# Will this change to a Trainium2 kernel pass its check?

The kernel runs 3 model parts in a row (gptneo, difft, gpt2xl) on the 8 cores of one Trainium2 chip. It is written with Tile and Bass and kept as a source tree under src/, which a build step joins into one file. The check builds it, runs it in the instruction-level simulator with the race detector on, and compares the outputs with a reference. The source before the change passes.

## The change

~~~diff
--- a/src/common/consts.py
+++ b/src/common/consts.py
@@ -3,7 +3,7 @@
 from src.common.stream import Load, landed
 from src.loads import J
 NEG = -1e30
-IDENT, MASK_D, MASK_F, SEL16, ROT, SELX, SEL6, SUM, HSEL, HALF, COLS = 0, 128, 256, 384, 400, 496, 544, 552, 808, 810, 812
+IDENT, MASK_D, MASK_F, SEL16, ROT, SELX, SEL6, SUM, HSEL, COLS = 0, 128, 256, 384, 400, 496, 544, 552, 808, 810
 def table():
     t = np.zeros((128, COLS), np.float32)
     i, j = np.arange(128)[:, None], np.arange(128)[None, :]
@@ -18,7 +18,6 @@
     for half in range(2):
         t[:, SUM + 128 * half : SUM + 128 * half + 128] = (i % 64 == j % 64) & (j // 64 == half)
         t[:, HSEL + half] = np.arange(128) // 64 == half
-        t[:, HALF + half] = np.arange(128) % 32 // 16 == half
     return t
 def loads(k):
     t = k.nc.inline_tensor(table(), name="cst_table")
@@ -41,7 +40,7 @@
     pool.tensor_copy(out=m.cb[:, :MASK_D], in_=m.cst[:, :MASK_D]).then_inc(s.cst_p, 1)
     k.pe.wait_ge(s.cst_p, 1)
     landed(pool, k, J["cst_m"])
-    for out, col, n in ((m.cb[:, MASK_D:], MASK_D, COLS - MASK_D), (m.ident[:], IDENT, 128), (m.hsel[:], HSEL, 2), (m.half[:], HALF, 2)):
+    for out, col, n in ((m.cb[:, MASK_D:], MASK_D, COLS - MASK_D), (m.ident[:], IDENT, 128), (m.hsel[:], HSEL, 2)):
         last = pool.tensor_copy(out=out, in_=m.cst[:, col : col + n])
     last.then_inc(s.cst_p, 1)
 def first(k, at, n):
--- a/src/gpt2xl/attn.py
+++ b/src/gpt2xl/attn.py
@@ -1,47 +1,42 @@
 from src.common.ctx import ACT, ALU, AX, BF16, G
 from src.common.stream import landed
-from src.gpt2xl.config import B, E, H, HP
-from src.gpt2xl.config import PAIRS as J2
-from src.gpt2xl.config import SCALE
+from src.gpt2xl.config import B, E, H, HP, R, SCALE, T
 from src.gpt2xl.keys import SLOTS
 from src.loads import J
-def quadrants():
-    return [(slice(64 * u + 32 * hp, 64 * u + 32 * hp + 32), u, hp) for u in range(2) for hp in range(HP)]
+def quadrants(k):
+    act, dve = (k.act, k.act.copy, k.s.xa_a), (k.dve, k.dve.tensor_copy, k.s.xa_v)
+    return [(slice(T * h, T * h + T), h, *(act, dve)[h // 2]) for h in range(H)]
 def scores(k, at, n):
-    m, s, pe, act, dve = k.m, k.s, k.pe, k.act, k.dve
+    m, s, pe, dve = k.m, k.s, k.pe, k.dve
     dve.memset(m.ptd[:], 0.0).then_inc(s.xa_v, 1)
     pe.wait_ge(s.q_v, 6)
     for u in (at["keys", SLOTS - 2], at["keys", SLOTS - 1]):
         pe.wait_ge(s.gfree[u % G], u // G + 1)
-    for i in range(4 * J2):
-        out = k.bank[4 + i // 32][:, i % 32 * 16 : i % 32 * 16 + 16]
-        last = pe.matmul(out, m.x_k[:, i, :], m.qd[:, i // 4 * 2 : i // 4 * 2 + 2, :, :], start=True, stop=True)
+    for i in range(2 * B):
+        out = k.psum[:, 4 * 512 + i * 8 : 4 * 512 + i * 8 + 8]
+        last = pe.matmul(out, m.x_k[:, i, :], m.qd[:, i // 2].rearrange("p h r -> p (h r)"), start=True, stop=True)
     last.then_inc(s.xa_pe, 1)
-    all_ = k.psum[:, 4 * 512 : 7 * 512].rearrange("p (i u h r) -> p i u h r", u=2, h=H, r=2)
+    all_ = k.psum[:, 4 * 512 : 4 * 512 + 16 * B].rearrange("p (i h r) -> p h i r", h=H, r=2)
     kept = m.x_s[:].rearrange("p (i r) -> p i r", r=2)
-    act.wait_ge(s.xa_pe, 1)
-    for q, u, hp in quadrants():
-        act.activation(out=kept[q], in_=all_[q, :, u, 2 * hp, :], func=ACT.Identity, scale=m.half[q, 0:1]).then_inc(s.xa_a, 1)
-    for i, (q, u, hp) in enumerate(quadrants()):
-        dve.wait_ge(s.xa_a, i + 1)
-        last = dve.scalar_tensor_tensor(out=kept[q], in0=all_[q, :, u, 2 * hp + 1, :], scalar=m.half[q, 1:2], in1=kept[q], op0=ALU.mult, op1=ALU.add)
-    last.then_inc(s.xa_v, 1)
+    for q, h, eng, copy, sem in quadrants(k):
+        eng.wait_ge(s.xa_pe, 1)
+        last = copy(out=kept[q], in_=all_[q, h])
+        if h % 2:
+            last.then_inc(sem, 1)
 def rows(k, at, n):
     m, s, pe = k.m, k.s, k.pe
+    pe.wait_ge(s.xa_a, 1)
     pe.wait_ge(s.xa_v, 2)
-    rows = m.x_s[:].rearrange("p (j r) -> p r j", r=8)
-    for r in range(8):
-        pe.transpose(k.bank[4 + r // 4][:J2, r % 4 * 128 : r % 4 * 128 + 128], rows[:, r, :], m.ident[:])
-    for u in range(2):
-        for hp in range(HP):
-            col = (u * HP + hp) * 2
-            last = pe.matmul(k.bank[6][:J2, col : col + 2], m.kd[:, hp, u::2], m.hsel[:], start=True, stop=True)
+    kept = m.x_s[:].rearrange("p (b r) -> p r b", r=R)
+    for r in range(R):
+        pe.transpose(k.bank[6][:B, r * 128 : r * 128 + 128], kept[:, r, :], m.ident[:])
+    for hp in range(HP):
+        last = pe.matmul(k.bank[4][:B, 2 * hp : 2 * hp + 2], m.kd[:, hp, :], m.hsel[:], start=True, stop=True)
     last.then_inc(s.xa_pe, 1)
 def softmax(k, at, n):
     m, s, act, dve = k.m, k.s, k.act, k.dve
-    W = 2 * H
-    past = k.psum[:J2, 4 * 512 : 6 * 512].rearrange("j (r g t) -> j g r t", r=8, g=W)
-    me = k.bank[6][:J2, :W]
+    past = k.bank[6][:B, :].rearrange("b (r h t) -> b h r t", r=R, h=H)
+    me = k.bank[4][:B, :H]
     dve.wait_ge(s.xa_pe, 2)
     dve.tensor_reduce(out=m.x_mx[:], in_=past, axis=AX.XY, op=ALU.max).then_inc(s.xa_v, 1)
     dve.wait_ge(s.xa_v, 3)
@@ -51,69 +46,55 @@
     dve.wait_ge(s.xa_v, 5)
     dve.scalar_tensor_tensor(out=m.x_t[:], in0=me, scalar=SCALE, in1=m.x_nm[:], op0=ALU.mult, op1=ALU.add).then_inc(s.xa_v, 1)
     act.wait_ge(s.xa_v, 5)
-    for g in range(W):
+    for h in range(H):
         last = act.activation(
-            out=m.x_p[:, :, g, :], in_=past[:, g], func=ACT.Exp, scale=SCALE, bias=m.x_nm[:, g : g + 1], accum_out=m.x_r[:, g : g + 1]
+            out=m.x_p[:, :, h, :], in_=past[:, h], func=ACT.Exp, scale=SCALE, bias=m.x_nm[:, h : h + 1], accum_out=m.x_r[:, h : h + 1]
         )
     last.then_inc(s.xa_a, 1)
     act.wait_ge(s.xa_v, 6)
     act.activation(out=m.x_es[:], in_=m.x_t[:], func=ACT.Exp).then_inc(s.xa_a, 1)
-    dve.wait_ge(s.xa_a, 6)
+    dve.wait_ge(s.xa_a, 3)
     dve.tensor_tensor(out=m.x_den[:], in0=m.x_r[:], in1=m.x_es[:], op=ALU.add).then_inc(s.xa_v, 1)
     dve.wait_ge(s.xa_v, 7)
     dve.reciprocal(out=m.x_ri[:], in_=m.x_den[:]).then_inc(s.xa_v, 1)
     dve.wait_ge(s.xa_v, 8)
-    ri = m.x_ri[:].unsqueeze(1).unsqueeze(3).to_broadcast([J2, 8, W, 16])
+    ri = m.x_ri[:].unsqueeze(1).unsqueeze(3).to_broadcast([B, R, H, T])
     dve.tensor_tensor(out=m.x_p[:], in0=m.x_p[:], in1=ri, op=ALU.mult).then_inc(s.xa_v, 1)
     dve.tensor_tensor(out=m.x_psf[:], in0=m.x_es[:], in1=m.x_ri[:], op=ALU.mult).then_inc(s.xa_v, 1)
     dve.wait_ge(s.xa_v, 10)
-    dve.tensor_copy(out=m.x_psx[:], in_=m.x_psf[:].unsqueeze(2).to_broadcast([J2, W, E])).then_inc(s.xa_v, 1)
+    dve.tensor_copy(out=m.x_psx[:], in_=m.x_psf[:].unsqueeze(2).to_broadcast([B, H, E])).then_inc(s.xa_v, 1)
 def spread(k, at, n):
-    m, s, pe, act, dve = k.m, k.s, k.pe, k.act, k.dve
-    pT = k.bank[6][:].bitcast(BF16)
-    me = pT[:, 8 * J2 : 12 * J2].rearrange("p (g u j) -> p g j u", g=HP, u=2)
+    m, s, pe, dve = k.m, k.s, k.pe, k.dve
+    pT, me = k.bank[5][:].bitcast(BF16), k.bank[6][:].bitcast(BF16)
     pe.wait_ge(s.xa_v, 9)
-    for r in range(8):
-        pe.transpose(pT[:, r * J2 : r * J2 + J2], m.x_p[:, r].rearrange("j g t -> j (g t)"), m.identb[:J2, :J2])
+    for r in range(R):
+        pe.transpose(pT[:, r * B : r * B + B], m.x_p[:, r].rearrange("b h t -> b (h t)"), m.identb[:B, :B])
     pe.wait_ge(s.xa_v, 11)
     for hp in range(HP):
-        for u in range(2):
-            col, g = (8 + hp * 2 + u) * J2, u * H + 2 * hp
-            last = pe.transpose(pT[:, col : col + J2], m.x_psx[:, g : g + 2, :].rearrange("j g e -> j (g e)"), m.identb[:J2, :J2])
+        last = pe.transpose(me[:, hp * B : hp * B + B], m.x_psx[:, 2 * hp : 2 * hp + 2, :].rearrange("b h e -> b (h e)"), m.identb[:B, :B])
     last.then_inc(s.xa_pe, 1)
-    for eng in (act, dve):
+    for q, h, eng, copy, sem in quadrants(k):
         eng.wait_ge(s.xa_pe, 3)
-    for q, u, hp in quadrants():
-        src = pT[q, : 8 * J2].rearrange("p (i r j) -> p j i r", i=4, r=2)
-        for h in range(2):
-            dst = m.ptd[q, :, :, u, :, 2 * hp + h]
-            if u:
-                last = dve.tensor_scalar(out=dst, in0=src, scalar1=m.half[q, h : h + 1], scalar2=None, op0=ALU.mult)
-            else:
-                last = act.activation(out=dst, in_=src, func=ACT.Identity, scale=m.half[q, h : h + 1])
-        if hp:
-            last.then_inc((s.xa_a, s.xa_v)[u], 1)
-    dve.wait_ge(s.xa_a, 7)
-    dve.tensor_tensor(
-        out=m.x_tv[:].rearrange("p g (j u) -> p g j u", u=2), in0=me, in1=m.x_qkv[:, 2 * HP :, :].rearrange("p g (j u) -> p g j u", u=2), op=ALU.mult
-    ).then_inc(s.xa_v, 1)
+        last = copy(out=m.ptd[q, :, :, :, h], in_=pT[q, : R * B].rearrange("p (i r b) -> p b i r", i=2, r=2))
+        if h % 2:
+            last.then_inc(sem, 1)
+    me = me[:, : HP * B].rearrange("p (g b) -> p g b", g=HP)
+    dve.tensor_tensor(out=m.x_tv[:], in0=me, in1=m.x_qkv[:, 2 * HP :, :], op=ALU.mult).then_inc(s.xa_v, 1)
 def mix(k, at, n):
     m, s, pe, act, dve = k.m, k.s, k.pe, k.act, k.dve
-    for u in range(2):
-        landed(pe, k, J[f"x_v{u}"])
-    pe.wait_ge(s.xa_a, 7)
+    pe.wait_ge(s.xa_a, 4)
     pe.wait_ge(s.xa_v, 12)
-    for i in range(4 * J2):
-        out = k.bank[4][:, i // 4 * 16 : i // 4 * 16 + 16]
-        rhs = m.ptd[:, i // 4, i % 4].rearrange("p u r h -> p (u r h)")
-        last = pe.matmul(out, m.x_v[:, i, :], rhs, start=i % 4 == 0, stop=i % 4 == 3)
+    for i in range(2 * B):
+        if i % B == 0:
+            landed(pe, k, J[f"x_v{i // B}"])
+        out = k.bank[4][:, i // 2 * 8 : i // 2 * 8 + 8]
+        last = pe.matmul(out, m.x_v[:, i, :], m.ptd[:, i // 2, i % 2].rearrange("p r h -> p (r h)"), start=i % 2 == 0, stop=i % 2 == 1)
     last.then_inc(s.xa_pe, 1)
     for half, (eng, copy, sem) in enumerate(((act, act.copy, s.xa_a), (dve, dve.tensor_copy, s.xa_v))):
         q = slice(E * half, E * half + E)
         eng.wait_ge(s.xa_pe, 4)
-        src = k.bank[4][q, : J2 * 16].rearrange("p (j u r h) -> p r h j u", u=2, r=2, h=H)[:, half]
-        copy(out=m.x_x[q, :, :].rearrange("p h (j u) -> p h j u", u=2), in_=src).then_inc(sem, 1)
-    pe.wait_ge(s.xa_a, 8)
+        copy(out=m.x_x[q, :, :], in_=k.bank[4][q, : B * 8].rearrange("p (b r h) -> p r h b", r=2, h=H)[:, half]).then_inc(sem, 1)
+    pe.wait_ge(s.xa_a, 5)
     pe.wait_ge(s.xa_v, 14)
     for half in range(2):
         last = pe.matmul(k.bank[6][:, : HP * B], m.sumsel[half], m.x_x[:, half::2, :], start=half == 0, stop=half == 1)
--- a/src/gpt2xl/config.py
+++ b/src/gpt2xl/config.py
@@ -3,7 +3,7 @@
 WIDE, HALF = C * P, D % P
 H, E, HP = 4, 64, 2
 COLS, STEP = H * E, 3 * E
-PAIRS = B // 2
+R, T = 4, 32
 HID, M = 800, 7
 LAST = HID - 128 * (M - 1)
 A = 6
--- a/src/gpt2xl/keys.py
+++ b/src/gpt2xl/keys.py
@@ -7,8 +7,7 @@
     at["keys", u] = n
     m, s, pe = k.m, k.s, k.pe
     if u % (SLOTS // 2) == 0:
-        for half in range(2):
-            landed(pe, k, J[f"x_k{u * 2 // SLOTS}{half}"])
+        landed(pe, k, J[f"x_k{u * 2 // SLOTS}"])
     b = n % G
     pe.wait_ge(s.gfree[b], n // G)
     bank = k.bank[b][:].bitcast(BF16)
--- a/src/gpt2xl/plan.py
+++ b/src/gpt2xl/plan.py
@@ -3,7 +3,7 @@
 from src.common import arena
 from src.common.ctx import BF16, F32
 from src.common.stream import Load
-from src.gpt2xl.config import A, B, C, COLS, D, E, H, HALF, HID, HP, LAST, M, P, PAIRS, STEP, VECS4, WIDE
+from src.gpt2xl.config import A, B, C, COLS, D, E, H, HALF, HID, HP, LAST, M, P, R, STEP, T, VECS4, WIDE
 def core_table():
     t = np.zeros((8, 128, 8), np.float32)
     for r in range(8):
@@ -12,9 +12,9 @@
         t[r, :, A] = r == 7
     return t.reshape(8 * 128, 8)
 def matrices(k, keys, qkv, out):
-    arena.row(k, keys, ("x_k", [128, PAIRS * 4, 128], BF16))
+    arena.row(k, keys, ("x_k", [128, 2 * B, 128], BF16))
     arena.row(k, qkv, ("x_wq", [P, C, COLS], BF16), ("x_wk", [P, C, COLS], BF16), ("x_wv", [P, C, COLS], BF16))
-    arena.row(k, qkv, ("x_v", [128, PAIRS * 4, 128], BF16))
+    arena.row(k, qkv, ("x_v", [128, 2 * B, 128], BF16))
     arena.row(k, keys, ("x_up", [P, C, HID], BF16))
     arena.row(k, qkv, ("x_dn", [128, M, D], BF16))
     return arena.row(k, out, ("x_wo", [128, HP, D], BF16), ("yrow", [80, 2048], BF16))
@@ -24,14 +24,14 @@
         k, at,
         ("x_ta", [128, 8, B], F32), ("x3n", [128, WIDE], BF16), ("x_h", [P, C, B], BF16), ("x_bn", [128, 4, 6], F32), ("x_mv", [128, 2], F32),
         ("x_ln", [128, 1], F32), ("x_rs", [128, 1], F32), ("x_own", [P, C, A], F32), ("x_qkv", [128, 6, B], F32),
-        ("qd", [128, B, H, 2], BF16), ("kd", [128, HP, B], F32), ("x_s", [128, PAIRS * 8], F32), ("x_x", [128, H, B], BF16),
-        *((f"x_{v}", [PAIRS, 2 * H], F32) for v in ("mx", "m2", "nm", "r", "t", "es", "den", "ri", "psf")),
+        ("qd", [128, B, H, 2], BF16), ("kd", [128, HP, B], F32), ("x_s", [128, R * B], F32), ("x_x", [128, H, B], BF16),
+        *((f"x_{v}", [B, H], F32) for v in ("mx", "m2", "nm", "r", "t", "es", "den", "ri", "psf")),
         ("x_tv", [128, HP, B], F32), ("x_mix", [128, HP, B], BF16), ("x_h2", [P, 8, C, A], BF16),
         ("x_pre", [128, M, B], F32), ("x_hid", [128, M, B], BF16), ("y2T", [P, C, A], BF16),
     )
 def weights(k, first, second):
-    arena.row(k, first, ("ptd", [128, PAIRS, 4, 2, 2, H], BF16))
-    arena.row(k, second, ("x_p", [PAIRS, 8, 2 * H, 16], BF16), ("x_psx", [PAIRS, 2 * H, E], BF16))
+    arena.row(k, first, ("ptd", [128, B, 2, 2, H], BF16))
+    arena.row(k, second, ("x_p", [B, R, H, T], BF16), ("x_psx", [B, H, E], BF16))
 def small(k):
     i, m, cleared = k.ins, k.m, [(k.s.cst_p, 2)]
     vec = lambda v: i["gpt2xl_" + v]
@@ -45,14 +45,11 @@
         Load("x_b_up", m.vrow4[6:VECS4, :], vec("b_up")[: HID - LAST].rearrange("(c p) -> c p", p=128)),
         Load("x_b_last", m.vrow5[:], vec("b_up")[HID - LAST :].rearrange("(c p) -> c p", c=1)),
     ]
-def cache(k, name, as_, pairs, gate):
-    lo, hi = pairs
-    src = k.ins[f"gpt2xl_{name}_past"].rearrange("(j u) h s e -> u j h s e", u=2)
-    dst = getattr(k.m, "x_" + name)[:, 4 * lo : 4 * hi, :].rearrange("p (j i) e -> p j (i e)", i=4)
-    return [
-        Load(f"{as_}{u}", dst[64 * u : 64 * u + 64], src[u][lo:hi, bass.ds(k.pid * 3, H), :, :].rearrange("j h (t r) e -> (h t) j (r e)", r=8), gate)
-        for u in range(2)
-    ]
+def cache(k, name, half, gate):
+    lo, hi = half * B // 2, (half + 1) * B // 2
+    src = k.ins[f"gpt2xl_{name}_past"][lo:hi, bass.ds(k.pid * 3, H), :, :].rearrange("b h (t r) e -> (h t) b (r e)", r=R)
+    dst = getattr(k.m, "x_" + name)[:, 2 * lo : 2 * hi, :].rearrange("p (b i) e -> p b (i e)", i=2)
+    return Load(f"x_{name}{half}", dst, src, gate)
 def tailed(name, dst, src, gate):
     return [
         Load(name, dst[:, : C - 1, :], src[: D - HALF, :].rearrange("(c p) n -> p c n", p=P), gate),
@@ -68,11 +65,11 @@
 def out_load(k, gate):
     return [Load("x_wo", k.m.x_wo[:], k.ins["gpt2xl_w_o"][bass.ds(k.pid * STEP, COLS), :].rearrange("(c p) n -> p c n", p=128), gate)]
 def first_keys(k, gate):
-    return cache(k, "k", "x_k0", (0, PAIRS // 2), gate)
+    return [cache(k, "k", 0, [*gate, (k.s.a2a_e0, 16)])]
 def other_keys(k, gate):
-    return cache(k, "k", "x_k1", (PAIRS // 2, PAIRS), gate)
+    return [cache(k, "k", 1, gate)]
 def value_load(k, gate):
-    return cache(k, "v", "x_v", (0, PAIRS), gate)
+    return [cache(k, "v", half, gate) for half in range(2)]
 def up_load(k):
     return tailed("x_up", k.m.x_up[:], k.ins["gpt2xl_w_up"], [(k.s.xa_pe, 1)])
 def down_loads(k):
--- a/src/layout.py
+++ b/src/layout.py
@@ -15,7 +15,7 @@
     k.base = (k.nc.sbuf_usable_end - k.nc.sbuf_bytes_remaining + 31) // 32 * 32
     part = arena.row(
         k, 0,
-        ("cb", [128, consts.COLS], BF16), ("ident", [128, 128], F32), ("hsel", [128, 2], F32), ("half", [128, 2], F32), ("ones", [128, 128], F32),
+        ("cb", [128, consts.COLS], BF16), ("ident", [128, 128], F32), ("hsel", [128, 2], F32), ("ones", [128, 128], F32),
         ("eps", [128, 1], F32), ("vc1", [128, neo.VECS], F32), ("vc2", [128, dif.VECS], F32), ("vc3", [xl.P, xl.VECS], F32),
         ("vc4", [128, xl.VECS4], F32), ("vc5", [xl.LAST, 1], F32), ("lamc", [dif.E, 4], F32), ("lamp", [dif.E, 2], F32), ("lame", [128, 2], F32),
         ("cutv", [128, 2], F32), ("x_core", [128, 8], F32), ("selown", [128, xl.A], BF16), ("x3", [128, xl.WIDE], BF16),
--- a/src/loads.py
+++ b/src/loads.py
@@ -6,7 +6,7 @@
     "dn0", "dn1",
     "cos", "sin", "g_h", "d_wq", "d_wk", "d_wv", "d_wo", "x_wq", "x_wq_4", "x_wk", "x_wk_4", "x_wv", "x_wv_4",
     "d_gate", "d_up", "d_dn",
-    "x_wo", "x_k00", "x_k01", "x_k10", "x_k11", "x_v0", "x_v1", "x_up", "x_up_4", "x_dn", "x_dl",
+    "x_wo", "x_k0", "x_k1", "x_v0", "x_v1", "x_up", "x_up_4", "x_dn", "x_dl",
 )
 J = {name: j for j, name in enumerate(ORDER)}
 
~~~

## Review

The change replaces the half-masked attention layout of gpt2xl by a four-quadrant layout and alters semaphore counts, load names and a gate on s.a2a_e0. Which lines of src/ name the semaphores xa_a, xa_v, xa_pe, a2a_e0, the helpers first_keys, other_keys, value_load, or PAIRS and half?

~~~text
$ grep -rnE 'xa_a\b|xa_v\b|xa_pe\b|a2a_e0|first_keys|other_keys|value_load|PAIRS|m\.half|HALF\b' src
src/schedule.py:108:        (load, xplan.first_keys, ("dv", 2)), (dqkv.turn, 2, KK),
src/schedule.py:115:        (xenter.norm, False), (doproj.tile, 3), (load, xplan.other_keys, ("do", 3)),
src/schedule.py:119:        (xenter.own_rows,), (load, xplan.value_load, ("xq",)), *keys(*range(6, 12)), (xattn.scores,), part(1, 0), (xattn.rows,),
src/common/consts.py:6:IDENT, MASK_D, MASK_F, SEL16, ROT, SELX, SEL6, SUM, HSEL, HALF, COLS = 0, 128, 256, 384, 400, 496, 544, 552, 808, 810, 812
src/common/consts.py:21:        t[:, HALF + half] = np.arange(128) % 32 // 16 == half
src/common/consts.py:44:    for out, col, n in ((m.cb[:, MASK_D:], MASK_D, COLS - MASK_D), (m.ident[:], IDENT, 128), (m.hsel[:], HSEL, 2), (m.half[:], HALF, 2)):
src/common/sems.py:11:    "in_v", "in_a", "q_v", "xa_pe", "xa_v", "xa_a", "f_v", "f_a", "f_r",
src/common/sems.py:17:    "ag_i0", "ag_i1", "ag_i2", "a2a_p0", "a2a_p1", "a2a_p2", "ag_f0", "ag_f1", "ag_f2", "a2a_e0", "a2a_e1", "a2a_e2",
src/gpt2xl/config.py:3:WIDE, HALF = C * P, D % P
src/gpt2xl/config.py:6:PAIRS = B // 2
src/gpt2xl/attn.py:4:from src.gpt2xl.config import PAIRS as J2
src/gpt2xl/attn.py:12:    dve.memset(m.ptd[:], 0.0).then_inc(s.xa_v, 1)
src/gpt2xl/attn.py:19:    last.then_inc(s.xa_pe, 1)
src/gpt2xl/attn.py:22:    act.wait_ge(s.xa_pe, 1)
src/gpt2xl/attn.py:24:        act.activation(out=kept[q], in_=all_[q, :, u, 2 * hp, :], func=ACT.Identity, scale=m.half[q, 0:1]).then_inc(s.xa_a, 1)
src/gpt2xl/attn.py:26:        dve.wait_ge(s.xa_a, i + 1)
src/gpt2xl/attn.py:27:        last = dve.scalar_tensor_tensor(out=kept[q], in0=all_[q, :, u, 2 * hp + 1, :], scalar=m.half[q, 1:2], in1=kept[q], op0=ALU.mult, op1=ALU.add)
src/gpt2xl/attn.py:28:    last.then_inc(s.xa_v, 1)
src/gpt2xl/attn.py:31:    pe.wait_ge(s.xa_v, 2)
src/gpt2xl/attn.py:39:    last.then_inc(s.xa_pe, 1)
src/gpt2xl/attn.py:45:    dve.wait_ge(s.xa_pe, 2)
src/gpt2xl/attn.py:46:    dve.tensor_reduce(out=m.x_mx[:], in_=past, axis=AX.XY, op=ALU.max).then_inc(s.xa_v, 1)
src/gpt2xl/attn.py:47:    dve.wait_ge(s.xa_v, 3)
src/gpt2xl/attn.py:48:    dve.tensor_tensor(out=m.x_m2[:], in0=m.x_mx[:], in1=me, op=ALU.max).then_inc(s.xa_v, 1)
src/gpt2xl/attn.py:49:    dve.wait_ge(s.xa_v, 4)
src/gpt2xl/attn.py:50:    dve.tensor_scalar(out=m.x_nm[:], in0=m.x_m2[:], scalar1=-SCALE, scalar2=None, op0=ALU.mult).then_inc(s.xa_v, 1)
src/gpt2xl/attn.py:51:    dve.wait_ge(s.xa_v, 5)
src/gpt2xl/attn.py:52:    dve.scalar_tensor_tensor(out=m.x_t[:], in0=me, scalar=SCALE, in1=m.x_nm[:], op0=ALU.mult, op1=ALU.add).then_inc(s.xa_v, 1)
src/gpt2xl/attn.py:53:    act.wait_ge(s.xa_v, 5)
src/gpt2xl/attn.py:58:    last.then_inc(s.xa_a, 1)
src/gpt2xl/attn.py:59:    act.wait_ge(s.xa_v, 6)
src/gpt2xl/attn.py:60:    act.activation(out=m.x_es[:], in_=m.x_t[:], func=ACT.Exp).then_inc(s.xa_a, 1)
src/gpt2xl/attn.py:61:    dve.wait_ge(s.xa_a, 6)
src/gpt2xl/attn.py:62:    dve.tensor_tensor(out=m.x_den[:], in0=m.x_r[:], in1=m.x_es[:], op=ALU.add).then_inc(s.xa_v, 1)
src/gpt2xl/attn.py:63:    dve.wait_ge(s.xa_v, 7)
src/gpt2xl/attn.py:64:    dve.reciprocal(out=m.x_ri[:], in_=m.x_den[:]).then_inc(s.xa_v, 1)
src/gpt2xl/attn.py:65:    dve.wait_ge(s.xa_v, 8)
src/gpt2xl/attn.py:67:    dve.tensor_tensor(out=m.x_p[:], in0=m.x_p[:], in1=ri, op=ALU.mult).then_inc(s.xa_v, 1)
src/gpt2xl/attn.py:68:    dve.tensor_tensor(out=m.x_psf[:], in0=m.x_es[:], in1=m.x_ri[:], op=ALU.mult).then_inc(s.xa_v, 1)
src/gpt2xl/attn.py:69:    dve.wait_ge(s.xa_v, 10)
(86 lines in all)
~~~

The list, cut at 40 of 86 lines, places the three loads at src/schedule.py lines 108, 115 and 119 and the fence counts in src/gpt2xl/attn.py. No a2a_e0 user outside src/common/sems.py line 17 was visible in the cut list. In what order does src/schedule.py run loads, keys, collectives and attention?

~~~text
$ cat -n src/schedule.py | sed -n '66,145p'
66	            steps += [(consts.vectors, 0)]
67	        if t == 3:
68	            steps = [
69	                (norm_in.stats, 4), (qkv.queries, 3), (consts.settle, 1), (attn.scores, 2), (own_in.load, 0), (norm_in.scale, 4), (qkv.keys, 3),
70	                (own_in.load, 1), (norm_in.turn, 4, 0), (attn.weights, 2), (exchange.attn_fold, 0), (qkv.values, 3), (attn.mix, 2),
71	                (exchange.attn_centre, 0), (norm_in.turn, 4, 1), (oproj.tile, 2), *((consts.vectors, i) for i in range(1, 6)), (consts.settle, 2),
72	            ]
73	        if t == 4:
74	            steps = [
75	                (exchange.attn_norm, 0, False), (attn.scores, 3), (qkv.queries, 4), (qkv.keys, 4), (attn.weights, 3), (attn.scores, 4),
76	                (attn.mix, 3), (qkv.values, 4), (oproj.tile, 3), (attn.weights, 4),
77	            ]
78	        n = go(k, at, n, *steps)
79	    return n
80	def feed(k, at, n):
81	    half, down = (lambda g, j, i: (ffn.up, g, j, i)), (lambda g, u: (ffn.down, g, u))
82	    up = lambda g, *js: [half(g, j, i) for j in js for i in range(2)]
83	    bulk = lambda k, end: dplan.attention_loads(k, end) + xplan.query_loads(k, end)
84	    n = go(
85	        k, at, n, half(0, 0, 0), (attn.mix, 4), half(0, 0, 1), (oproj.tile, 4), (load, bulk, ("o", 4)), (load, xplan.other_loads),
86	        half(0, 1, 0), (exchange.attn_fold, 1), half(0, 1, 1), (exchange.attn_centre, 1), half(0, 2, 0), (exchange.attn_norm, 1, True),
87	        half(0, 2, 1), *up(0, 3), (exchange.attn_fold, 2), down(0, 0), (exchange.attn_centre, 2), down(0, 1), (exchange.attn_norm, 2, True),
88	        down(0, 2), down(0, 3), *up(1, 0, 1), half(1, 2, 0), (dex.enter_fold, 0), half(1, 2, 1), (dex.enter_norm, 0, True), *up(1, 3),
89	        *up(2, *range(4)), (load, dplan.gate_loads, ("up", 2)),
90	    )
91	    n = go(
92	        k, at, n, (own.fetch,), (dprep.cut,), (dprep.tables,), (dqkv.heads, 0, Q), (dqkv.heads, 0, KK), (dqkv.turn, 0, Q), (dqkv.values, 0),
93	        (dqkv.turn, 0, KK), down(1, 0), (dattn.scores, 0), (dattn.exps, 0), down(1, 1), (dattn.weights, 0), (dattn.turn, 0), down(1, 2), (dattn.mix, 0),
94	        down(1, 3), (dattn.out, 0), down(1, 4), (doproj.tile, 0), down(1, 5), down(1, 6), down(1, 7), (dex.attn_fold, 0), down(2, 0),
95	        (dex.attn_norm, 0, False), *(down(2, u) for u in range(1, 4)), (dex.enter_fold, 1),
96	    )
97	    return go(
98	        k, at, n, down(3, 0), (dex.enter_norm, 1, False), down(3, 1), (dex.enter_fold, 2), down(3, 2), (dex.enter_norm, 2, False), down(3, 3),
99	        (load, dplan.down_load, ("dn", 3)), (load, xplan.out_load, ("dn", 3)),
100	    )
101	def difft(k, at, n):
102	    part, gate, down = (lambda g, c: (dffn.up, g, c)), (lambda g, c: (dffn.gate, g, c)), (lambda g, u: (dffn.down, g, u))
103	    up = lambda g, c: [part(g, c), gate(g, c)]
104	    keys = lambda *us: [(xkeys.turn, u) for u in us]
105	    n = go(
106	        k, at, n, *up(0, 0), *up(0, 1), *up(0, 2), *up(0, 3), (own.fetch,), (dqkv.heads, 1, Q), (dqkv.heads, 1, KK), (neo_out.last,),
107	        (dqkv.turn, 1, Q), (dqkv.heads, 2, Q), (dqkv.turn, 1, KK), (dqkv.heads, 2, KK), (dqkv.values, 1), (dqkv.turn, 2, Q), (dqkv.values, 2),
108	        (load, xplan.first_keys, ("dv", 2)), (dqkv.turn, 2, KK),
109	    )
110	    n = go(
111	        k, at, n, (dattn.scores, 1), (dattn.exps, 1), down(0, 0), down(0, 1), (dattn.weights, 1), down(0, 2), (dattn.turn, 1), (dattn.scores, 2),
112	        (dattn.mix, 1), (dattn.exps, 2), (rows.prepare, 0, k.m.y0T[:], E["d3"], True), (dattn.out, 1), (dattn.weights, 2), (doproj.tile, 1),
113	        (rows.publish, 0, k.m.y0T[:]), (dattn.turn, 2), (dattn.scores, 3), (dattn.mix, 2), (dattn.exps, 3), (dex.fold_out, 0), (xenter.send,),
114	        (dattn.out, 2), (dattn.weights, 3), (doproj.tile, 2), (dattn.turn, 3), *keys(0), (dattn.mix, 3), *keys(1, 2), (dattn.out, 3),
115	        (xenter.norm, False), (doproj.tile, 3), (load, xplan.other_keys, ("do", 3)),
116	    )
117	    n = go(
118	        k, at, n, *keys(3, 4, 5), (dex.attn_fold, 1), (xenter.pick,), (dex.attn_norm, 1, False), (xqkv.project,), (rows.arrived, 0),
119	        (xenter.own_rows,), (load, xplan.value_load, ("xq",)), *keys(*range(6, 12)), (xattn.scores,), part(1, 0), (xattn.rows,),
120	        (load, xplan.up_load), (xattn.softmax,), part(1, 1), gate(1, 0), gate(1, 1), part(1, 2), (xattn.spread,), part(1, 3), (xattn.mix,),
121	        (load_by_act, xplan.down_loads), gate(1, 2), gate(1, 3),
122	    )
123	    return go(
124	        k, at, n, (xblocks.oproj,), (own.fetch,), (dex.attn_fold, 2), down(1, 0), (dex.attn_norm, 2, False), *(down(1, u) for u in range(1, 6)),
125	        (xex.attn_fold,), part(2, 0), (xex.attn_centre,), part(2, 1), (xex.attn_norm,), gate(2, 0), gate(2, 1), *up(2, 2), *up(2, 3),
126	        (dex.fold_out, 1), (rows.prepare, 1, k.m.y1T[:, :, :48], E["e1"]), (rows.publish, 1, k.m.y1T[:, :, :48]), (rows.arrived, 1),
127	        (xblocks.up,), *(down(2, u) for u in range(3)),
128	    )
129	def gpt2xl(k, at, n):
130	    last, y2 = k.m.y1T[:, :, 48:], k.m.y2T[:]
131	    go(
132	        k, at, n, (xblocks.down,), (dex.fold_out, 2), (rows.prepare, 2, last, E["e2"]), (rows.publish, 2, last),
133	        (xex.fold_out,), (rows.prepare, 3, y2, E["x1"]), (rows.publish, 3, y2), (rows.arrived, 2), (rows.arrived, 3),
134	    )
~~~

src/schedule.py line 108 runs first_keys after neo_out.last and before difft attention of group 1; line 115 loads the other keys, line 119 the values, with part(1, 0) between xattn.scores and xattn.rows. Which lines outside attn.py and schedule.py wait on or increment xa_a, xa_v or xa_pe, and where is a name of the a2a_ or gfree family built?

~~~text
$ grep -rnE 'a2a_|a2a\b|gfree|def load|def landed|s\.x_?[a-z]*_(pe|a|v)\b.*(xblocks|1[0-9]|[7-9])|xa_(pe|a|v)\"|s\.q_v' src
src/gptneo/own_in.py:6:def load(k, at, n, half):
src/gptneo/norm_in.py:27:        pe.wait_ge(s.gfree[b], n // G)
src/gptneo/norm_in.py:45:    last.then_inc(s.gfree[b], 1)
src/gptneo/attn.py:13:    pe.wait_ge(s.gfree[nq % G], nq // G + 1)
src/gptneo/attn.py:54:    pe.wait_ge(s.gfree[nv % G], nv // G + 1)
src/gptneo/attn.py:55:    pe.wait_ge(s.gfree[b], n // G)
src/gptneo/attn.py:66:    act.activation(out=out[:].rearrange("p h e -> p (h e)"), in_=k.bank[b][:, : H * 128], func=ACT.Copy).then_inc(s.gfree[b], 1)
src/gptneo/plan.py:21:def loads(k, consts):
src/gptneo/plan.py:41:        *(Load(f"dn{h}", m.dn[:, 4 * h : 4 * h + 4, :], down[:, 4 * h : 4 * h + 4, :], [(k.s.a2a_o0, 16)]) for h in range(2)),
src/gptneo/ffn.py:25:        pe.wait_ge(s.gfree[b], slot // G)
src/gptneo/ffn.py:41:    last.then_inc(s.gfree[b], 1)
src/gptneo/ffn.py:50:        pe.wait_ge(s.gfree[at["up", g] % G], at["up", g] // G + 1)
src/gptneo/ffn.py:58:        send(k, DOWN[x], E[f"d{x}"], n, getattr(s, f"a2a_d{x}"))
src/gptneo/exchange.py:19:    ps = own.fold(k, e, (getattr(s, f"a2a_o{g}"), exchange.SENDERS), [m.recv[:, t, :] for t in GROUPS[g]], m.sel16, D, C, A)
src/gptneo/qkv.py:19:        pe.wait_ge(s.gfree[j % G], j // G + 1)
src/gptneo/qkv.py:21:        pe.wait_ge(s.gfree[n % G], n // G)
src/gptneo/qkv.py:36:    ).then_inc(s.gfree[n % G], 1)
src/gptneo/qkv.py:45:        pe.wait_ge(s.gfree[b], n // G)
src/gptneo/qkv.py:50:    dve.tensor_copy(out=m.v[:, t, :], in_=k.bank[b][:, : H * E]).then_inc(s.gfree[b], 1)
src/gptneo/out.py:9:    ps = own.fold(k, e, (getattr(s, f"a2a_d{x}"), exchange.SENDERS), [m.recv[:, t, :] for t in tiles], m.sel16, D, C, A, alone)
src/gptneo/oproj.py:14:    pe.wait_ge(s.gfree[nmix % G], nmix // G + 1)
src/gptneo/oproj.py:22:        send(k, GROUPS[g], E[f"o{g}"], n - 1, getattr(s, f"a2a_o{g}"))
src/schedule.py:39:def load(k, at, n, make, *slots):
src/schedule.py:41:def load_by_act(k, at, n, make):
src/common/partial.py:6:    pe.wait_ge(s.gfree[b], n // G)
src/common/stream.py:15:def landed(eng, k, j):
src/common/rows.py:13:    ins.then_inc(k.s.gfree[b], 1)
src/common/rows.py:16:        eng.wait_ge(k.s.gfree[j % G], j // G + 1)
src/common/rows.py:23:        pe.wait_ge(s.gfree[b], n // G)
src/common/rows.py:41:        last.then_inc(s.gfree[b], 1)
src/common/consts.py:23:def loads(k):
src/common/consts.py:80:    k.pe.wait_ge(s.gfree[b], n // G)
src/common/consts.py:84:    k.dve.tensor_copy(out=out, in_=ps).then_inc(s.gfree[b], 1)
src/common/sems.py:11:    "in_v", "in_a", "q_v", "xa_pe", "xa_v", "xa_a", "f_v", "f_a", "f_r",
src/common/sems.py:16:    "a2a_o0", "a2a_o1", "a2a_o2", "ag_h0", "ag_h1", "ag_h2", "a2a_d0", "a2a_d1", "a2a_d2", "a2a_d3",
src/common/sems.py:17:    "ag_i0", "ag_i1", "ag_i2", "a2a_p0", "a2a_p1", "a2a_p2", "ag_f0", "ag_f1", "ag_f2", "a2a_e0", "a2a_e1", "a2a_e2",
src/common/sems.py:18:    "ag_x", "a2a_x0", "ag_g", "a2a_x1",
src/common/sems.py:27:    k.s.gfree = [k.tc.alloc_semaphore(f"gfree{b}") for b in range(G)]
src/difft/attn.py:59:    pe.wait_ge(s.gfree[nv % G], nv // G + 1)
src/difft/attn.py:60:    pe.wait_ge(s.gfree[b], n // G)
(103 lines in all)
~~~

The schedule fixes the order of the steps but shows neither the waits of a load nor the counters behind landed. How does src/common/stream.py, which src/common/consts.py imports for Load and landed, place loads on queues, apply their gates and count their arrival?

~~~text
$ cat -n src/common/stream.py | sed -n '1,80p'
1	RING = 16
2	RUN = 1024
3	class Load:
4	    def __init__(self, name, dst, src, gate=(), long=False):
5	        self.name, self.dst, self.src, self.gate, self.long = name, dst, src, gate, long
6	def issue(k, order, loads, eng=None):
7	    eng = eng or k.sp
8	    for ld in loads:
9	        j = order[ld.name]
10	        if j >= RING:
11	            eng.wait_ge(k.s.ld[j % RING], 16 * (j // RING))
12	        for sem, value in ld.gate:
13	            eng.wait_ge(sem, value)
14	        eng.dma_start(out=ld.dst, in_=ld.src, max_dma_last_dim=RUN if ld.long else None).then_inc(k.s.ld[j % RING], 16)
15	def landed(eng, k, j):
16	    eng.wait_ge(k.s.ld[j % RING], 16 * (j // RING + 1))
~~~

src/common/stream.py lines 6 to 16 give each load a ring slot, from index 16 on a wait for the earlier loads of that slot, and its gates, on engine k.sp by default; src/gptneo/plan.py line 41 already gates on a2a_o0 with 16. Outside xa users stay unread. Where are SENDERS, send, k.sp and the e-exchange used?

~~~text
$ grep -rnE 'SENDERS|def send|send\(|k\.sp\b|f"a2a_e|k\.s\.a2a|def fold|E = |issue\(' src
src/gptneo/config.py:3:H, E = 2, 128
src/gptneo/config.py:6:SCALE = 0.0884
src/gptneo/plan.py:41:        *(Load(f"dn{h}", m.dn[:, 4 * h : 4 * h + 4, :], down[:, 4 * h : 4 * h + 4, :], [(k.s.a2a_o0, 16)]) for h in range(2)),
src/gptneo/ffn.py:58:        send(k, DOWN[x], E[f"d{x}"], n, getattr(s, f"a2a_d{x}"))
src/gptneo/exchange.py:7:def send(k, tiles, x, n, rx):
src/gptneo/exchange.py:19:    ps = own.fold(k, e, (getattr(s, f"a2a_o{g}"), exchange.SENDERS), [m.recv[:, t, :] for t in GROUPS[g]], m.sel16, D, C, A)
src/gptneo/out.py:5:def fold(k, x, alone=False):
src/gptneo/out.py:9:    ps = own.fold(k, e, (getattr(s, f"a2a_d{x}"), exchange.SENDERS), [m.recv[:, t, :] for t in tiles], m.sel16, D, C, A, alone)
src/gptneo/oproj.py:22:        send(k, GROUPS[g], E[f"o{g}"], n - 1, getattr(s, f"a2a_o{g}"))
src/sections.py:25:                k.sp.dma_start(out=rows, in_=src[:, (t - lo) * 16 : (t - lo) * 16 + 16, :], max_dma_last_dim=2048, cond=first)
src/sections.py:26:        k.sp.dma_start(out=k.outs[2].rearrange("(s a) d -> s a d", s=8), in_=k.rows[3][:, :, :], cond=first)
src/schedule.py:40:    stream.issue(k, J, make(k, *([(k.s.gfull[at[j] % G], at[j] // G + 1)] for j in slots)))
src/schedule.py:42:    stream.issue(k, J, make(k), k.act)
src/schedule.py:45:    stream.issue(k, J, by_act, k.act)
src/schedule.py:46:    stream.issue(k, J, first)
src/schedule.py:47:    k.pid = k.sp.partition_id()
src/schedule.py:49:    stream.issue(k, J, rest(ours, small + xplan.small(k)))
src/common/stream.py:6:def issue(k, order, loads, eng=None):
src/common/stream.py:7:    eng = eng or k.sp
src/common/own.py:4:TABLE = "natural_log_exp_and_others"
src/common/own.py:12:def fold(k, e, rx, parts, sel, width, chunks, a, alone=False):
src/common/exchange.py:3:SENDERS, READ = 16, 16
src/common/sems.py:15:REMOTE = (
src/order.py:2:E = {name: i for i, name in enumerate(ROWS)}
src/difft/config.py:6:SCALE = 0.102062073
src/difft/plan.py:51:    gate = [*gate, (k.s.a2a_d0, 16)]
src/difft/ffn.py:57:        send(k, g, E[f"e{g}"], n, getattr(s, f"a2a_e{g}"))
src/difft/exchange.py:11:def send(k, g, x, n, rx):
src/difft/exchange.py:35:    ps = own.fold(k, e, (getattr(s, f"a2a_p{g}"), exchange.SENDERS), recv(k, g), m.sel16, D, C, A)
src/difft/exchange.py:40:def fold_out(k, at, n, g):
src/difft/exchange.py:44:    ps = own.fold(k, e, (getattr(s, f"a2a_e{g}"), exchange.SENDERS), recv(k, g), m.sel16, D, C, A, alone=True)
src/difft/oproj.py:23:        send(k, g, E[f"p{g}"], n - 1, getattr(s, f"a2a_p{g}"))
src/build.py:14:NAME = (SRC / "NAME").read_text().strip()
src/gpt2xl/config.py:10:SCALE = 0.125
src/gpt2xl/enter.py:6:def send(k, at, n):
src/gpt2xl/enter.py:17:    dve.wait_ge(s.ag_x, exchange.SENDERS)
src/gpt2xl/exchange.py:10:    ps = own.fold(k, e, (s.a2a_x0, exchange.SENDERS), [m.x_recv[:]], m.sel6, D, C, A)
src/gpt2xl/exchange.py:27:def fold_out(k, at, n):
src/gpt2xl/exchange.py:30:    ps = own.fold(k, e, (s.a2a_x1, exchange.SENDERS), [m.x_recv[:]], m.sel6, D, C, A, alone=True)
src/gpt2xl/blocks.py:8:def send(k, n, lhs, weights, x, rx):
(42 lines in all)
~~~

SENDERS is 16 in src/common/exchange.py line 3, and src/difft/exchange.py line 44 already waits a2a_e0 for that value, so the gate has a full target; the cut list showed no send on k.sp. Do gpt2xl files other than attn.py wait on xa_a, xa_v, xa_pe, or use banks 4 to 6, with what counts?

~~~text
$ grep -rnE 'bank\[[4-7]|psum\[|\.xa_(a|v|pe)|G, |G = |bank =|def notify|reset|clear' src
src/gptneo/own_in.py:13:    ps = k.bank[7][:].bitcast(BF16)[:, : 8 * T * A].rearrange("p (c t) -> p c t", c=8)
src/gptneo/norm_in.py:28:    bank = k.bank[b][:].bitcast(BF16)
src/gptneo/attn.py:16:        out = k.bank[4 + hh]
src/gptneo/attn.py:33:    pT = k.bank[6][:].bitcast(BF16)
src/gptneo/qkv.py:29:    bank = k.bank[n % G]
src/common/ctx.py:8:G = 4
src/common/arena.py:16:    k.bank = [k.psum[:, b * 512 : b * 512 + 512] for b in range(8)]
src/common/stream.py:1:RING = 16
src/common/rows.py:24:        bank = k.bank[b][:].bitcast(BF16)
src/common/consts.py:5:NEG = -1e30
src/common/consts.py:11:    t[:, MASK_D : MASK_D + 128] = np.where(j > i, NEG, 0)
src/common/consts.py:12:    t[:, MASK_F : MASK_F + 128] = np.where(j <= i, NEG, 0)
src/common/own.py:19:    out = k.bank[7][:p, : chunks * n * a].rearrange("p (c t) -> p c t", c=chunks)
src/common/own.py:32:    k.pe.matmul(k.bank[7][:p, lo:hi], k.m.ones[:p, :p], k.m.ex_st[:p, lo:hi], start=True, stop=True).then_inc(k.s.ex_pe, count[0])
src/common/own.py:50:    dve.tensor_scalar(out=m.ex_mm[:p, :n], in0=k.bank[7][:p, :n], scalar1=1.0 / width, scalar2=None, op0=ALU.mult).then_inc(s.ex_v, 1)
src/common/own.py:68:    act.activation(out=m.ex_ln[:p, :n], in_=k.bank[7][:p, :n], func=ACT.Ln, scale=1.0 / width, bias=m.eps[:p, 0:1]).then_inc(s.ex_a, 1)
src/common/softmax.py:6:        dve.reduce_max(out=mx[:, h : h + 1], in_=k.bank[4 + h][:, :w], axis=AX.X).then_inc(v[0], 1)
src/common/softmax.py:16:            out=p, in_=k.bank[4 + h][:, :w], func=ACT.Exp, scale=scale, bias=nm[:, h : h + 1], accum_out=rs[:, h : h + 1]
src/difft/attn.py:16:        out = k.bank[4 + hh]
src/difft/attn.py:39:    pT = k.bank[6]
src/difft/attn.py:88:    bank = k.bank[b][:].bitcast(BF16)
src/difft/ffn.py:30:    b, sg = slot % G, (m.sg0, m.sg1)[c2 % 2]
src/difft/qkv.py:14:    b, qb = n % G, own(k, "qb", g)
src/difft/qkv.py:37:    b, hc = n % G, own(k, "hc", g)
src/difft/qkv.py:61:    b, r = nh % G, n % G
src/difft/prep.py:27:    ps = k.bank[6][:].bitcast(BF16)
src/gpt2xl/attn.py:12:    dve.memset(m.ptd[:], 0.0).then_inc(s.xa_v, 1)
src/gpt2xl/attn.py:17:        out = k.bank[4 + i // 32][:, i % 32 * 16 : i % 32 * 16 + 16]
src/gpt2xl/attn.py:19:    last.then_inc(s.xa_pe, 1)
src/gpt2xl/attn.py:20:    all_ = k.psum[:, 4 * 512 : 7 * 512].rearrange("p (i u h r) -> p i u h r", u=2, h=H, r=2)
src/gpt2xl/attn.py:22:    act.wait_ge(s.xa_pe, 1)
src/gpt2xl/attn.py:24:        act.activation(out=kept[q], in_=all_[q, :, u, 2 * hp, :], func=ACT.Identity, scale=m.half[q, 0:1]).then_inc(s.xa_a, 1)
src/gpt2xl/attn.py:26:        dve.wait_ge(s.xa_a, i + 1)
src/gpt2xl/attn.py:28:    last.then_inc(s.xa_v, 1)
src/gpt2xl/attn.py:31:    pe.wait_ge(s.xa_v, 2)
src/gpt2xl/attn.py:34:        pe.transpose(k.bank[4 + r // 4][:J2, r % 4 * 128 : r % 4 * 128 + 128], rows[:, r, :], m.ident[:])
src/gpt2xl/attn.py:38:            last = pe.matmul(k.bank[6][:J2, col : col + 2], m.kd[:, hp, u::2], m.hsel[:], start=True, stop=True)
src/gpt2xl/attn.py:39:    last.then_inc(s.xa_pe, 1)
src/gpt2xl/attn.py:43:    past = k.psum[:J2, 4 * 512 : 6 * 512].rearrange("j (r g t) -> j g r t", r=8, g=W)
src/gpt2xl/attn.py:44:    me = k.bank[6][:J2, :W]
(93 lines in all)
~~~

The layout file is in the change through the half tile, and src/gpt2xl/plan.py shrinks several rows whose neighbours may move. Which offsets does src/layout.py give to the keys, qkv, ptd and x_p rows, and which other tiles lie at the same bytes?

~~~text
$ cat -n src/layout.py | sed -n '1,80p'
1	from src.common import arena, consts, sems
2	from src.common.ctx import BF16, F32
3	from src.difft import config as dif
4	from src.difft import plan as dplan
5	from src.gpt2xl import config as xl
6	from src.gpt2xl import plan as xplan
7	from src.gptneo import config as neo
8	from src.gptneo import plan as nplan
9	def take(k):
10	    sems.take(k)
11	    place(k)
12	    arena.banks(k)
13	    consts.views(k)
14	def place(k):
15	    k.base = (k.nc.sbuf_usable_end - k.nc.sbuf_bytes_remaining + 31) // 32 * 32
16	    part = arena.row(
17	        k, 0,
18	        ("cb", [128, consts.COLS], BF16), ("ident", [128, 128], F32), ("hsel", [128, 2], F32), ("half", [128, 2], F32), ("ones", [128, 128], F32),
19	        ("eps", [128, 1], F32), ("vc1", [128, neo.VECS], F32), ("vc2", [128, dif.VECS], F32), ("vc3", [xl.P, xl.VECS], F32),
20	        ("vc4", [128, xl.VECS4], F32), ("vc5", [xl.LAST, 1], F32), ("lamc", [dif.E, 4], F32), ("lamp", [dif.E, 2], F32), ("lame", [128, 2], F32),
21	        ("cutv", [128, 2], F32), ("x_core", [128, 8], F32), ("selown", [128, xl.A], BF16), ("x3", [128, xl.WIDE], BF16),
22	        ("ex_sq", [128, 512], F32), ("ex_ta", [128, 512], F32), ("ex_st", [128, 32], F32), ("ex_mm", [128, 32], F32),
23	        ("ex_ln", [128, 32], F32), ("ex_rs", [128, 32], F32), ("hown0", [128, 512], BF16), ("hown1", [128, 512], BF16),
24	        ("res", [128, neo.C, neo.T * neo.A], F32), ("y0T", [128, neo.C, neo.T * neo.A], BF16),
25	    )
26	    recv = arena.row(k, part, ("part0", [128, 2, 2048], BF16), ("part1", [128, 2, 2048], BF16))
27	    arena.row(k, part, ("cst", [128, consts.COLS], F32))
28	    arena.row(
29	        k, recv + 16384,
30	        ("vb1", [128, neo.B_UP], BF16), ("vrow1", [neo.M, 128], BF16), ("vb2", [128, dif.VECS], BF16), ("lamr", [4, dif.E], BF16),
31	        ("vrow3", [xl.VECS, xl.P], BF16), ("vrow4", [xl.VECS4, 128], BF16), ("vrow5", [1, xl.LAST], BF16),
32	    )
33	    gather = arena.row(k, recv, ("recv", [128, 5, 2048], BF16))
34	    arena.row(k, recv + 1024, ("d_recv", [128, 5, dif.D], BF16))
35	    arena.row(k, recv + 16384, ("x_recv", [xl.B, xl.WIDE], BF16))
36	    front = arena.row(
37	        k, gather, ("hT0", [128, 8, 16, 32], BF16), ("hT1", [128, 8, 16, 32], BF16), ("hT2", [128, 8, 16, 16], BF16), ("hid0", [128, 8, 2, 128], BF16)
38	    )
39	    arena.row(k, gather + 12288, ("xrow", [80, 2048], BF16))
40	    arena.row(k, gather + 4096, ("d_h0", [128, 8, 12, 16], BF16))
41	    dplan.third(k, gather)
42	    xplan.weights(k, gather + 4096, gather)
43	    arena.row(k, gather + 8192, ("yrow2", [xl.A, 2048], BF16))
44	    arena.row(k, gather + 16384, ("yrow3", [16, dif.D], BF16))
45	    arena.row(k, gather + 8192, ("d_h1", [128, 8, 12, 32], BF16))
46	    arena.row(k, gather + 16384, ("d_h2", [128, 8, 12, 16], BF16))
47	    arena.row(k, front - 4096, ("d_hid", [128, 4, 2, 128], BF16))
48	    up = nplan.front(k, front)
49	    qkv = dplan.attention(k, front)
50	    out = qkv + 24576
51	    down, end = nplan.ffn(k, up, up + 32768, out)
52	    dplan.extra(k, out + 6144)
53	    ends = [dplan.gates(k, up) - down, dplan.work(k, down) - end, xplan.matrices(k, front, qkv, out) - up, xplan.work(k, down + 12800) - end]
54	    print("layout", end, k.nc.sbuf_usable_end - k.base - end, ends)
55	    assert max(ends) <= 0
~~~

src/layout.py lines 36 to 55 place ptd at gather+4096, x_p at gather, keys at front and the work row at down+12800. The cut list did not reach bank or fence users after attn.py. Which gpt2xl lines outside the diff wait on high xa counts, touch qd or kd, or still name m.half, PAIRS or removed names?

~~~text
$ grep -rnE 'wait_ge\(k?\.?s\.xa_(v|a|pe), ([5-9]|1[0-9])|k\.s\.xa_|import .*PAIRS|m\.half|x_k[0-9]|"x_(v|k)|m\.x_mix|m\.qd|m\.kd|s\.q_v|x_dn|x_up\[|x_tv' src
src/common/consts.py:44:    for out, col, n in ((m.cb[:, MASK_D:], MASK_D, COLS - MASK_D), (m.ident[:], IDENT, 128), (m.hsel[:], HSEL, 2), (m.half[:], HALF, 2)):
src/loads.py:9:    "x_wo", "x_k00", "x_k01", "x_k10", "x_k11", "x_v0", "x_v1", "x_up", "x_up_4", "x_dn", "x_dl",
src/gpt2xl/attn.py:4:from src.gpt2xl.config import PAIRS as J2
src/gpt2xl/attn.py:13:    pe.wait_ge(s.q_v, 6)
src/gpt2xl/attn.py:18:        last = pe.matmul(out, m.x_k[:, i, :], m.qd[:, i // 4 * 2 : i // 4 * 2 + 2, :, :], start=True, stop=True)
src/gpt2xl/attn.py:24:        act.activation(out=kept[q], in_=all_[q, :, u, 2 * hp, :], func=ACT.Identity, scale=m.half[q, 0:1]).then_inc(s.xa_a, 1)
src/gpt2xl/attn.py:27:        last = dve.scalar_tensor_tensor(out=kept[q], in0=all_[q, :, u, 2 * hp + 1, :], scalar=m.half[q, 1:2], in1=kept[q], op0=ALU.mult, op1=ALU.add)
src/gpt2xl/attn.py:38:            last = pe.matmul(k.bank[6][:J2, col : col + 2], m.kd[:, hp, u::2], m.hsel[:], start=True, stop=True)
src/gpt2xl/attn.py:51:    dve.wait_ge(s.xa_v, 5)
src/gpt2xl/attn.py:53:    act.wait_ge(s.xa_v, 5)
src/gpt2xl/attn.py:59:    act.wait_ge(s.xa_v, 6)
src/gpt2xl/attn.py:61:    dve.wait_ge(s.xa_a, 6)
src/gpt2xl/attn.py:63:    dve.wait_ge(s.xa_v, 7)
src/gpt2xl/attn.py:65:    dve.wait_ge(s.xa_v, 8)
src/gpt2xl/attn.py:69:    dve.wait_ge(s.xa_v, 10)
src/gpt2xl/attn.py:75:    pe.wait_ge(s.xa_v, 9)
src/gpt2xl/attn.py:78:    pe.wait_ge(s.xa_v, 11)
src/gpt2xl/attn.py:91:                last = dve.tensor_scalar(out=dst, in0=src, scalar1=m.half[q, h : h + 1], scalar2=None, op0=ALU.mult)
src/gpt2xl/attn.py:93:                last = act.activation(out=dst, in_=src, func=ACT.Identity, scale=m.half[q, h : h + 1])
src/gpt2xl/attn.py:96:    dve.wait_ge(s.xa_a, 7)
src/gpt2xl/attn.py:98:        out=m.x_tv[:].rearrange("p g (j u) -> p g j u", u=2), in0=me, in1=m.x_qkv[:, 2 * HP :, :].rearrange("p g (j u) -> p g j u", u=2), op=ALU.mult
src/gpt2xl/attn.py:103:        landed(pe, k, J[f"x_v{u}"])
src/gpt2xl/attn.py:104:    pe.wait_ge(s.xa_a, 7)
src/gpt2xl/attn.py:105:    pe.wait_ge(s.xa_v, 12)
src/gpt2xl/attn.py:116:    pe.wait_ge(s.xa_a, 8)
src/gpt2xl/attn.py:117:    pe.wait_ge(s.xa_v, 14)
src/gpt2xl/attn.py:121:    dve.wait_ge(s.xa_pe, 5)
src/gpt2xl/attn.py:123:        out=m.x_mix[:].rearrange("p g b -> p (g b)"), in0=k.bank[6][:, : HP * B], in1=m.x_tv[:].rearrange("p g b -> p (g b)"), op=ALU.add
src/gpt2xl/attn.py:125:    dve.wait_ge(s.xa_v, 15)
src/gpt2xl/attn.py:127:        out=m.x_mix[E:, HP - 1, :], in0=m.x_mix[E:, HP - 1, :], scalar1=m.x_core[E:, 6:7], scalar2=None, op0=ALU.mult
src/gpt2xl/plan.py:6:from src.gpt2xl.config import A, B, C, COLS, D, E, H, HALF, HID, HP, LAST, M, P, PAIRS, STEP, VECS4, WIDE
src/gpt2xl/plan.py:15:    arena.row(k, keys, ("x_k", [128, PAIRS * 4, 128], BF16))
src/gpt2xl/plan.py:17:    arena.row(k, qkv, ("x_v", [128, PAIRS * 4, 128], BF16))
src/gpt2xl/plan.py:19:    arena.row(k, qkv, ("x_dn", [128, M, D], BF16))
src/gpt2xl/plan.py:29:        ("x_tv", [128, HP, B], F32), ("x_mix", [128, HP, B], BF16), ("x_h2", [P, 8, C, A], BF16),
src/gpt2xl/plan.py:71:    return cache(k, "k", "x_k0", (0, PAIRS // 2), gate)
src/gpt2xl/plan.py:73:    return cache(k, "k", "x_k1", (PAIRS // 2, PAIRS), gate)
src/gpt2xl/plan.py:75:    return cache(k, "v", "x_v", (0, PAIRS), gate)
src/gpt2xl/plan.py:77:    return tailed("x_up", k.m.x_up[:], k.ins["gpt2xl_w_up"], [(k.s.xa_pe, 1)])
src/gpt2xl/plan.py:79:    gate = [(k.s.xa_pe, 4)]
(54 lines in all)
~~~

The layout shows x_p and the third row of difft both at gather, and the gpt2xl work row at down+12800 against the difft work row at down. What tiles, with which sizes and loads, does src/difft/plan.py place there, so that shared bytes can be computed?

~~~text
$ cat -n src/difft/plan.py | sed -n '1,75p'
1	from src.common import arena
2	from src.common.ctx import BF16, F32
3	from src.common.stream import Load
4	from src.difft.config import C, D, E, H, M, T, V
5	def attention(k, at):
6	    return arena.row(
7	        k, at,
8	        ("d_wq", [128, C, H * E], BF16), ("d_wk", [128, C, H * E], BF16), ("d_wv", [128, C, V], BF16), ("d_wo", [E, H, D], BF16),
9	        ("cs", [E, 2, T * 128], BF16), ("d_k", [E, H, T * 128], BF16), ("d_v", [128, T, V], BF16),
10	        ("ghb", [128, V], F32), ("csr", [128, 2, T, 2, 48], BF16), ("ghr", [128, V], BF16),
11	    )
12	def gates(k, at):
13	    at = arena.row(k, at, ("d_gate", [128, C, M * 128], BF16), ("d_up", [128, C, M * 128], BF16))
14	    first = arena.row(
15	        k, at,
16	        ("hc_0", [128, C, 1, 128], BF16), ("qb_0", [E, 2, H, 128], BF16), ("rt1_0", [E, 256], BF16), ("rt2_0", [E, 256], BF16),
17	        ("d_p_0", [128, H, 128], BF16), ("d_dg_0", [128, H, 128], BF16), ("d_pT_0", [128, 1, 128], BF16), ("d_mixT_0", [E, H, 128], BF16),
18	        ("d_mix_0", [128, V], BF16), ("d_st_0", [128, 16], F32),
19	    )
20	    last = arena.row(
21	        k, at, ("rt1_1", [E, 512], BF16), ("rt2_1", [E, 512], BF16), ("qb_2", [E, 2, H, 128], BF16), ("y1T", [128, C, T * 16], BF16),
22	        ("sg0", [128, 256], F32), ("sg1", [128, 256], F32),
23	    )
24	    return max(first, last)
25	def extra(k, at):
26	    return arena.row(k, at, ("d_q_0", [E, H, 128], BF16), ("d_sq_0", [128, V], BF16))
27	def work(k, at):
28	    return arena.row(
29	        k, at,
30	        ("d_dn", [128, M, D], BF16), ("hc_1", [128, C, 2, 128], BF16), ("d_q_1", [E, H, T * 128], BF16), ("qb_1", [E, 2, H, 256], BF16),
31	        ("d_p_1", [128, H, 512], BF16), ("d_p_2", [128, H, 512], BF16), ("d_pT_1", [128, T, 128], BF16), ("d_sq_1", [128, V], BF16),
32	        ("d_mix_1", [128, V], BF16), ("d_mix_2", [128, V], BF16), ("d_mixT_1", [E, H, 128], BF16), ("d_mixT_2", [E, H, 128], BF16),
33	        ("d_st_1", [128, 16], F32), ("d_st_2", [128, 16], F32), ("d_dg_1", [128, H, 128], BF16), ("d_dg_2", [128, H, 128], BF16),
34	    )
35	def single(k, name, i):
36	    return getattr(k.m, f"{name}_{min(i, 1)}")
37	def third(k, at):
38	    return arena.row(k, at, ("hc_2", [128, C, 1, 128], BF16))
39	def own(k, name, g):
40	    return getattr(k.m, f"{name}_{g}")
41	def double(k, name, i):
42	    return getattr(k.m, f"{name}_{2 - i % 2 if i else 0}")
43	def small(k):
44	    i, m = k.ins, k.m
45	    col = lambda name, at: Load("d_" + name, m.vb2[:, at : at + C], i["difft_" + name].rearrange("(p c) -> p c", c=C))
46	    return [col("g_a", 0), col("g_m", C)], [Load("lam", m.lamr[:], i["difft_lam"][:, :])]
47	def matrix(k, name):
48	    return k.ins["difft_w_" + name].rearrange("(p c) n -> p c n", c=C)
49	def attention_loads(k, gate):
50	    i, m = k.ins, k.m
51	    gate = [*gate, (k.s.a2a_d0, 16)]
52	    turn = lambda name, j: Load(name, m.csr[:, j, :, 0, :], i["difft_" + name].rearrange("(t p) f -> p t f", p=128), gate)
53	    return [
54	        turn("cos", 0), turn("sin", 1),
55	        Load("g_h", m.ghr[:], i["difft_g_h"][:].partition_broadcast(128), gate),
56	        *(Load("d_w" + n, getattr(m, "d_w" + n)[:], matrix(k, n), gate, True) for n in "qkv"),
57	        Load("d_wo", m.d_wo[:], k.ins["difft_w_o"].rearrange("(c p) n -> p c n", p=E), gate),
58	    ]
59	def gate_loads(k, gate):
60	    return [Load("d_gate", k.m.d_gate[:], matrix(k, "mgate"), gate, True), Load("d_up", k.m.d_up[:], matrix(k, "mup"), gate, True)]
61	def down_load(k, gate):
62	    return [Load("d_dn", k.m.d_dn[:], k.ins["difft_w_mdown"].rearrange("(c p) n -> p c n", p=128), [*gate, (k.s.ag_i2, 16)])]
~~~

src/layout.py hands every row to arena.row, and the removed half tile shifts what follows it in the first row. How does src/common/arena.py align each tile, and does a row return its exact end?

~~~text
$ cat -n src/common/arena.py | sed -n '1,40p'
1	from src.common.ctx import F32
2	def place(k, name, shape, dtype, offset):
3	    size = 4 if dtype == F32 else 2
4	    for n in shape[1:]:
5	        size *= n
6	    t = k.nc.alloc_sbuf_tensor_at(name, list(shape), dtype, offset=k.base + offset)
7	    setattr(k.m, name, t)
8	    k.placed.append(t)
9	    return offset + (size + 31) // 32 * 32
10	def row(k, offset, *specs):
11	    for name, shape, dtype in specs:
12	        offset = place(k, name, shape, dtype, offset)
13	    return offset
14	def banks(k):
15	    k.psum = k.nc.alloc_psum_tensor("psum", [128, 8 * 512], F32)
16	    k.bank = [k.psum[:, b * 512 : b * 512 + 512] for b in range(8)]
17	def everything(k):
18	    return [t[:] for t in (*k.placed, k.psum)]
~~~

src/common/arena.py line 9 rounds each tile up to 32 bytes, so each [B, H] vector of 16 bytes keeps its 32-byte slot, and the offsets within the work row stay, while the row as a whole moves down by the 32-byte slot of the removed half tile. The fence users listed end at count 15 in attn.py. How does src/gpt2xl/keys.py slice x_k per slot against the batch halves of x_k0 and x_k1?

~~~text
$ cat -n src/gpt2xl/keys.py | sed -n '1,40p'
1	from src.common.ctx import BF16, G
2	from src.common.stream import landed
3	from src.gpt2xl.config import B
4	from src.loads import J
5	SLOTS = B * 2 // 8
6	def turn(k, at, n, u):
7	    at["keys", u] = n
8	    m, s, pe = k.m, k.s, k.pe
9	    if u % (SLOTS // 2) == 0:
10	        for half in range(2):
11	            landed(pe, k, J[f"x_k{u * 2 // SLOTS}{half}"])
12	    b = n % G
13	    pe.wait_ge(s.gfree[b], n // G)
14	    bank = k.bank[b][:].bitcast(BF16)
15	    for i in range(8):
16	        last = pe.transpose(bank[:, i * 128 : i * 128 + 128], m.x_k[:, u * 8 + i, :], m.identb[:])
17	    last.then_inc(s.gfull[b], 1)
18	    eng = k.dve if n % 2 else k.act
19	    copy = eng.tensor_copy if n % 2 else eng.copy
20	    eng.wait_ge(s.gfull[b], n // G + 1)
21	    copy(out=m.x_k[:, u * 8 : u * 8 + 8, :].rearrange("p i s -> p (i s)"), in_=bank[:]).then_inc(s.gfree[b], 1)
22	    return n + 1
~~~

The lines of src/gpt2xl/keys.py decide whether each slot waits for its own half. Still open are the layout of qd against the new one-row product, the writers of kd, and the batch size. Where in gpt2xl are qd, kd and x_qkv written and B defined?

~~~text
$ grep -rnE 'qd\b|kd\b|x_qkv|q_v|^(B|D|P|C|WIDE)\b|\bB,|m\.half|PAIRS|SLOTS|xa_.*1[0-9]\)|landed\(' src/gpt2xl
src/gpt2xl/config.py:2:B, D, P, C = 48, 1600, 128, 13
src/gpt2xl/config.py:3:WIDE, HALF = C * P, D % P
src/gpt2xl/config.py:6:PAIRS = B // 2
src/gpt2xl/attn.py:3:from src.gpt2xl.config import B, E, H, HP
src/gpt2xl/attn.py:4:from src.gpt2xl.config import PAIRS as J2
src/gpt2xl/attn.py:6:from src.gpt2xl.keys import SLOTS
src/gpt2xl/attn.py:13:    pe.wait_ge(s.q_v, 6)
src/gpt2xl/attn.py:14:    for u in (at["keys", SLOTS - 2], at["keys", SLOTS - 1]):
src/gpt2xl/attn.py:18:        last = pe.matmul(out, m.x_k[:, i, :], m.qd[:, i // 4 * 2 : i // 4 * 2 + 2, :, :], start=True, stop=True)
src/gpt2xl/attn.py:24:        act.activation(out=kept[q], in_=all_[q, :, u, 2 * hp, :], func=ACT.Identity, scale=m.half[q, 0:1]).then_inc(s.xa_a, 1)
src/gpt2xl/attn.py:27:        last = dve.scalar_tensor_tensor(out=kept[q], in0=all_[q, :, u, 2 * hp + 1, :], scalar=m.half[q, 1:2], in1=kept[q], op0=ALU.mult, op1=ALU.add)
src/gpt2xl/attn.py:38:            last = pe.matmul(k.bank[6][:J2, col : col + 2], m.kd[:, hp, u::2], m.hsel[:], start=True, stop=True)
src/gpt2xl/attn.py:69:    dve.wait_ge(s.xa_v, 10)
src/gpt2xl/attn.py:78:    pe.wait_ge(s.xa_v, 11)
src/gpt2xl/attn.py:91:                last = dve.tensor_scalar(out=dst, in0=src, scalar1=m.half[q, h : h + 1], scalar2=None, op0=ALU.mult)
src/gpt2xl/attn.py:93:                last = act.activation(out=dst, in_=src, func=ACT.Identity, scale=m.half[q, h : h + 1])
src/gpt2xl/attn.py:98:        out=m.x_tv[:].rearrange("p g (j u) -> p g j u", u=2), in0=me, in1=m.x_qkv[:, 2 * HP :, :].rearrange("p g (j u) -> p g j u", u=2), op=ALU.mult
src/gpt2xl/attn.py:103:        landed(pe, k, J[f"x_v{u}"])
src/gpt2xl/attn.py:105:    pe.wait_ge(s.xa_v, 12)
src/gpt2xl/attn.py:117:    pe.wait_ge(s.xa_v, 14)
src/gpt2xl/attn.py:125:    dve.wait_ge(s.xa_v, 15)
src/gpt2xl/plan.py:6:from src.gpt2xl.config import A, B, C, COLS, D, E, H, HALF, HID, HP, LAST, M, P, PAIRS, STEP, VECS4, WIDE
src/gpt2xl/plan.py:15:    arena.row(k, keys, ("x_k", [128, PAIRS * 4, 128], BF16))
src/gpt2xl/plan.py:17:    arena.row(k, qkv, ("x_v", [128, PAIRS * 4, 128], BF16))
src/gpt2xl/plan.py:26:        ("x_ln", [128, 1], F32), ("x_rs", [128, 1], F32), ("x_own", [P, C, A], F32), ("x_qkv", [128, 6, B], F32),
src/gpt2xl/plan.py:27:        ("qd", [128, B, H, 2], BF16), ("kd", [128, HP, B], F32), ("x_s", [128, PAIRS * 8], F32), ("x_x", [128, H, B], BF16),
src/gpt2xl/plan.py:28:        *((f"x_{v}", [PAIRS, 2 * H], F32) for v in ("mx", "m2", "nm", "r", "t", "es", "den", "ri", "psf")),
src/gpt2xl/plan.py:33:    arena.row(k, first, ("ptd", [128, PAIRS, 4, 2, 2, H], BF16))
src/gpt2xl/plan.py:34:    arena.row(k, second, ("x_p", [PAIRS, 8, 2 * H, 16], BF16), ("x_psx", [PAIRS, 2 * H, E], BF16))
src/gpt2xl/plan.py:71:    return cache(k, "k", "x_k0", (0, PAIRS // 2), gate)
src/gpt2xl/plan.py:73:    return cache(k, "k", "x_k1", (PAIRS // 2, PAIRS), gate)
src/gpt2xl/plan.py:75:    return cache(k, "v", "x_v", (0, PAIRS), gate)
src/gpt2xl/enter.py:4:from src.gpt2xl.config import A, B, B_A, B_O, C, D, G_A, P
src/gpt2xl/enter.py:14:    for pad in (m.x3[:, D:], m.x3n[:, D:], m.x_recv[:, D:], m.qd[:]):
src/gpt2xl/enter.py:16:    last.then_inc(s.q_v, 1)
src/gpt2xl/qkv.py:3:from src.gpt2xl.config import B, B_QKV, C, E, HALF, HP, P
src/gpt2xl/qkv.py:14:        landed(pe, k, J["x_w" + "qkv"[part]])
src/gpt2xl/qkv.py:15:        landed(pe, k, J["x_w" + "qkv"[part] + "_4"])
src/gpt2xl/qkv.py:25:        out=m.x_qkv[:], in0=k.bank[b][:, : 6 * B].rearrange("p (m t) -> p m t", m=6), in1=bias, op=ALU.add
src/gpt2xl/qkv.py:28:    dve.wait_ge(s.q_v, 1)
(53 lines in all)
~~~

The src/gpt2xl/keys.py lines, with src/gpt2xl/config.py line 2, answer the slot question: B is 48, SLOTS is 48 times 2 over 8, so 12, and slots 0 and 6 start the two halves. The qd writer was cut from the list. Does the changed kernel pass the check?

## Verdict

1. The change puts head and 32 key groups on the 128 partitions, one batch row per product, without half masks; it renames loads and gates x_k0 on a2a_e0.
2. Counts: xa_a now goes 1 scores, 2 and 3 exponentials, 4 spread, 5 mix, and the waits are 1, 3, 4, 5. xa_v stays memset 1, scores 2, softmax 3 to 11, spread 12 and 13, mix from 14 on. The up and down gates on xa_pe 1 and 4 keep their meaning.
3. Banks: scores fill 16*48 = 768 columns from bank 4, rows use banks 6 and 4 after both score copies, spread uses banks 5 and 6 after xa_v 9 and 11, which follow the softmax reads. G is 4, so generic slots use banks 0 to 3.
4. Memory: arena.py line 9 rounds to 32, so the 16-byte vectors keep their slots; ptd and x_p end inside their old bytes. x_p now covers 48 partitions, over hc_2, which is declared on 128.
5. Loads: 12 slots of 8 blocks, so slot 6 is block 48, the start of x_k1; x_v splits at block 48 too.
6. Gate, the weightiest risk: k.sp would block, but a2a_e0 is already awaited by fold_out 0 (schedule line 113) before keys(0), and no load is issued between lines 108 and 115. SENDERS is 16, matching the gate. Likely no cycle.
7. Open: the qd writer was not read, though the old product used the same r columns; the DMA limits were not read. Both likely hold.

Forecast: passes.

## The check

~~~text
tile_stack_gptneo_difft_gpt2xl.py: 44 modules, 1883 lines
Relative error of output 0 in the simulator: 4.185e-03
Relative error of output 1 in the simulator: 6.129e-03
Relative error of output 2 in the simulator: 7.353e-03
1 passed
~~~

## What the pass rests on

The changed kernel passed with relative errors up to 7.353e-03. The changed code no longer passes the ACT half of the score copy through DVE, so rows waits on xa_a 1 itself; part(1, 0) stands between scores and rows on the schedule. Do the waits of part in src/difft/ffn.py order PE after ACT work issued after the scores?

~~~text
$ cat -n src/difft/ffn.py | sed -n '1,60p'
1	from src.common import exchange, partial
2	from src.common.ctx import ACT, ALU, G
3	from src.common.stream import landed
4	from src.difft.config import A, C, GROUPS, M
5	from src.difft.exchange import hT, send
6	from src.loads import J
7	from src.order import E
8	def up(k, at, n, g, c2):
9	    at["gu", g, c2] = n
10	    m, s, pe = k.m, k.s, k.pe
11	    h = hT(k, g)
12	    w = len(GROUPS[g]) * 128
13	    b = n % G
14	    if c2 == 0:
15	        pe.wait_ge(getattr(s, f"ag_f{g}"), 16)
16	        if g == 0:
17	            landed(pe, k, J["d_gate"])
18	            landed(pe, k, J["d_up"])
19	    pe.wait_ge(s.gfree[b], n // G)
20	    for i, weights in enumerate((m.d_gate, m.d_up)):
21	        out = k.bank[b][:, i * w : i * w + w].rearrange("p (r t) -> p r t", r=8)
22	        for c in range(C):
23	            last = pe.matmul(out, weights[:, c, c2 * 128 : c2 * 128 + 128], h[:, :, c, :], start=c == 0, stop=c == C - 1)
24	    last.then_inc(s.gfull[b], 1)
25	    return n + 1
26	def gate(k, at, n, g, c2):
27	    m, s, act, dve = k.m, k.s, k.act, k.dve
28	    slot, nt = at["gu", g, c2], len(GROUPS[g])
29	    w = nt * 128
30	    b, sg = slot % G, (m.sg0, m.sg1)[c2 % 2]
31	    act.wait_ge(s.gfull[b], slot // G + 1)
32	    if c2 >= 2:
33	        sg_2 = at["gu", g, c2 - 2]
34	        act.wait_ge(s.gfree[sg_2 % G], sg_2 // G + 1)
35	    act.activation(out=sg[:, :w], in_=k.bank[b][:, :w], func=ACT.Silu).then_inc(s.sg_a, 1)
36	    dve.wait_ge(s.sg_a, M * g + c2 + 1)
37	    if c2 == 0:
38	        read = at["gd", g - 1] if g else at["dn", 3]
39	        dve.wait_ge(s.gfull[read % G], read // G + 1)
40	    dve.tensor_tensor(
41	        out=m.d_hid[:, c2, :nt, :].rearrange("p t (r a) -> p r t a", a=A), in0=sg[:, :w].rearrange("p (r t a) -> p r t a", r=8, a=A),
42	        in1=k.bank[b][:, w : 2 * w].rearrange("p (r t a) -> p r t a", r=8, a=A), op=ALU.mult,
43	    ).then_inc(s.gfree[b], 1)
44	def down(k, at, n, g, u):
45	    m, s, pe = k.m, k.s, k.pe
46	    i, cb = u // 3, u % 3
47	    nup = at["gu", g, M - 1]
48	    part, after = exchange.buffer(k, E[f"e{g}"])[0], exchange.free(k, E[f"e{g}"])
49	    if i == 0 and cb == 0:
50	        pe.wait_ge(s.gfree[nup % G], nup // G + 1)
51	        if g == 0:
52	            landed(pe, k, J["d_dn"])
53	    cols = slice(cb * 512, cb * 512 + 512)
54	    partial.product(k, n, [m.d_hid[:, c, i, :] for c in range(M)], [m.d_dn[:, c, cols] for c in range(M)], part[:, i, cols], after)
55	    at["gd", g] = n
56	    if u == 3 * len(GROUPS[g]) - 1:
57	        send(k, g, E[f"e{g}"], n, getattr(s, f"a2a_e{g}"))
58	    return n + 1
~~~

Which lines of the changed src/gpt2xl/attn.py wait on or increment xa_a, and is the wait for value 1 on pe present a single time?

~~~text
$ grep -rnE 'xa_a|xa_v, 2\)|def ' src/gpt2xl/attn.py
6:def quadrants(k):
7:    act, dve = (k.act, k.act.copy, k.s.xa_a), (k.dve, k.dve.tensor_copy, k.s.xa_v)
9:def scores(k, at, n):
26:def rows(k, at, n):
28:    pe.wait_ge(s.xa_a, 1)
29:    pe.wait_ge(s.xa_v, 2)
36:def softmax(k, at, n):
53:    last.then_inc(s.xa_a, 1)
55:    act.activation(out=m.x_es[:], in_=m.x_t[:], func=ACT.Exp).then_inc(s.xa_a, 1)
56:    dve.wait_ge(s.xa_a, 3)
66:def spread(k, at, n):
83:def mix(k, at, n):
85:    pe.wait_ge(s.xa_a, 4)
93:    for half, (eng, copy, sem) in enumerate(((act, act.copy, s.xa_a), (dve, dve.tensor_copy, s.xa_v))):
97:    pe.wait_ge(s.xa_a, 5)
~~~

The attn.py list gives the xa_a lines and the wait on xa_v 2. The part step waits on gfree for its slot itself, at src/difft/ffn.py line 19; the down step calls partial.product, whose wait on gfree is at src/common/partial.py line 6. Which slot does that wait refer to, and is any other wait on PE taken there?

~~~text
$ cat -n src/common/partial.py | sed -n '1,30p'
1	from src.common import rows
2	from src.common.ctx import G
3	def product(k, n, lhs, weights, out, after, act=False):
4	    s, pe, b = k.s, k.pe, n % G
5	    tok, width = out.shape
6	    pe.wait_ge(s.gfree[b], n // G)
7	    for c, (x, w) in enumerate(zip(lhs, weights)):
8	        last = pe.matmul(k.bank[b][:tok, :width], x, w, start=c == 0, stop=c == len(lhs) - 1)
9	    last.then_inc(s.gfull[b], 1)
10	    rows.evacuate(k, n, out, width, after, act)
11	    return n + 1
~~~

In src/gpt2xl/attn.py line 28 is the single wait of pe on xa_a 1, and part only waits on gfree of an earlier slot and on ag_f1, neither shown to follow the ACT score copy. Is that wait what keeps the PE transposes of x_s behind the ACT writes?

Before the change DVE waited for the ACT copies and rows needed just xa_v 2. Now ACT writes x_s of heads 0 and 1, DVE those of heads 2 and 3, and neither waits for the other. The wait of pe on xa_a 1 in rows orders the transposes of x_s, and the products into bank 4, behind the ACT copies out of banks 4 and 5. Without it PE reads x_s while ACT may still write it, and xa_v 2 says nothing of ACT: a data race.

~~~diff
--- a/src/gpt2xl/attn.py
+++ b/src/gpt2xl/attn.py
@@ -25,7 +25,6 @@
             last.then_inc(sem, 1)
 def rows(k, at, n):
     m, s, pe = k.m, k.s, k.pe
-    pe.wait_ge(s.xa_a, 1)
     pe.wait_ge(s.xa_v, 2)
     kept = m.x_s[:].rearrange("p (b r) -> p r b", r=R)
     for r in range(R):
~~~

Data race: the race detector should stop the run with a RaceCondition between the ACT score copy and PE, on x_s or on PSUM bank 4, since no other wait orders them.

~~~text
tile_stack_gptneo_difft_gpt2xl.py: 44 modules, 1882 lines
E   concourse.bass_interp.WorkerRaceCondition: Worker process crashed during simulation: 1 (exit code 1), 4 (exit code 1), 5 (exit code 1), 6 (exit code 1), 7 (exit code 1), 8 (exit code 1)
E   Worker 1 raised bass_rust.RaceCondition: Single-core race (core 0)
E   READ(timed_kernel/x_s_245) without proper synchronization with prior op WRITE(timed_kernel/x_s_245) which is Activation instruction #223, but this READ is only synchronized with Activation instructions through #222.
E   Prior Instruction I-4363 : ACT TensorCopy wait:S[xa_pe]>=1 out=[dt.float32@timed_kernel/x_s_245_set:[[192, 32], [1, 192]]] in=[dt.float32@psum_set+2048:[[4096, 32], [8, 96], [1, 2]]]  layer=timed_kernel
E   Current Instruction I-4397 :  PE Matmult wait:S[xa_v]>=2 out=[dt.float32@psum_set+3072:[[4096, 48], [1, 128]]] in=[dt.float32@timed_kernel/ident_95_set:[[128, 128], [1, 128]], dt.float32@timed_kernel/x_s_245_set:[[192, 128], [4, 48]]] start_tensor_calc=True stop_tensor_calc=True is_transpose=True tile_size=(128, 64) tile_position=(0, 0)  layer=timed_kernel
E   Prior WRITE AP: PhysicalAccessPattern(ap=[[192, 32], [1, 192]], offset=0, dtype=dt.float32, dynamic_ap_info=None, memref='timed_kernel/x_s_245', memsetref='timed_kernel/x_s_245_set', shape_register=None, bass_ap=None)
E   Current READ AP: PhysicalAccessPattern(ap=[[192, 128], [4, 48]], offset=0, dtype=dt.float32, dynamic_ap_info=None, memref='timed_kernel/x_s_245', memsetref='timed_kernel/x_s_245_set', shape_register=None, bass_ap=None)
E   Shadow view of prior WRITE:1987
E   Shadow view of current READ:2002
E   Prior Instruction Traceback:
E     File "test_sim_stack_gptneo_difft_gpt2xl.py", line 1161, in test_tile_stack_gptneo_difft_gpt2xl
E       _rtest()
E     File "test_sim_stack_gptneo_difft_gpt2xl.py", line 867, in test_tile_stack_gptneo_difft_gpt2xl
E       _ret = tile_stack_gptneo_difft_gpt2xl_kernel(tc, ins, outs)
E     File "src/main.py:9, in tile_stack_gptneo_difft_gpt2xl_kernel
E       schedule__run(common_ctx__Ctx(tc, ins, outs))
E     File "src/schedule.py:30, in schedule__run
E       n = schedule__difft(k, at, n)
E     File "src/schedule.py:117, in schedule__difft
E       n = schedule__go(
E     File "src/schedule.py:36, in schedule__go
E       after = step(k, at, n, *args)
E     File "src/gpt2xl/attn.py:23, in gpt2xl_attn__scores
E       last = copy(out=kept[q], in_=all_[q, h])
E   Current Instruction Traceback:
E     File "test_sim_stack_gptneo_difft_gpt2xl.py", line 1161, in test_tile_stack_gptneo_difft_gpt2xl
E       _rtest()
E     File "test_sim_stack_gptneo_difft_gpt2xl.py", line 867, in test_tile_stack_gptneo_difft_gpt2xl
E       _ret = tile_stack_gptneo_difft_gpt2xl_kernel(tc, ins, outs)
E     File "src/main.py:9, in tile_stack_gptneo_difft_gpt2xl_kernel
E       schedule__run(common_ctx__Ctx(tc, ins, outs))
E     File "src/schedule.py:30, in schedule__run
E       n = schedule__difft(k, at, n)
E     File "src/schedule.py:117, in schedule__difft
E       n = schedule__go(
E     File "src/schedule.py:36, in schedule__go
E       after = step(k, at, n, *args)
E     File "src/gpt2xl/attn.py:31, in gpt2xl_attn__rows
E       pe.transpose(k.bank[6][:gpt2xl_config__B, r * 128 : r * 128 + 128], kept[:, r, :], m.ident[:])
E   caused by RuntimeError: in instruction I-4397: OpDebugInfo(OpDebugInfoData { op_name: None, tensorizer_id: None, filename: Some("tile_stack_gptneo_difft_gpt2xl.py"), lineno: Some(1196), bass_funcname: Some("gpt2xl_attn__rows"), kernel_name: Some("test_tile_stack_gptneo_difft_gpt2xl:timed_kernel"), 
E   (The other workers' errors are in this exception's `raised`, and on stderr.)
1 failed
~~~

## Why

In the changed src/gpt2xl/attn.py, scores lets ACT write x_s for heads 0 and 1 and DVE for heads 2 and 3, and rows waits on PE for xa_a 1 and xa_v 2 before it transposes x_s. The changed kernel passed. With the xa_a wait alone removed, worker 1 raised RaceCondition: the PE transpose, which carried the wait for xa_v 2, read x_s unsynchronized with the ACT copy. The runs do not isolate the bank choices, the regrouped loads or the a2a_e0 gate on x_k0.

In the two versions that passed, the transposes of x_s stood behind ACT's writes, before the change through DVE's waits on xa_a and then xa_v 2, afterwards through PE's own wait on xa_a 1; the version with neither link failed.

Read before the verdict: src/schedule.py:66-145, src/common/stream.py:1-80, src/layout.py:1-80, src/difft/plan.py:1-75, src/common/arena.py:1-40, src/gpt2xl/keys.py:1-40.
